# Will this change to a Trainium2 kernel pass its check?

The kernel runs 3 model parts in a row (nemotron, olmoe, olmo) on the 8 cores of one Trainium2 chip. It is written with Tile and Bass and kept as a source tree under src/, which a build step joins into one file. The check builds it, runs it in the instruction-level simulator with the race detector on, and compares the outputs with a reference. The source before the change passes.

## The change

~~~diff
--- a/src/common/stages.py
+++ b/src/common/stages.py
@@ -8,6 +8,7 @@
     "e.attend",
     "e.rows",
     "e.share",
+    "e.late",
     "e.overflow",
     "e.gather",
     "e.expand",
--- a/src/nemotron/down.py
+++ b/src/nemotron/down.py
@@ -56,6 +56,7 @@
         move_out(L, k, by_columns(L.part_right)[:, k], ps[:], L.rstd_rows[:, 0:1])
     scatter_rows(L, L.parts_right[:], L.part_right[:])
 def send_below(L):
+    below(L, (2,))
     flat = lambda tile: tile[:].rearrange("p q c -> p (q c)")
     L.xchg.scatter(flat(L.parts_below), flat(L.part_below), "R (h S a) f -> S (R h a) f", sizes={"h": 2})
 
--- a/src/nemotron/finish.py
+++ b/src/nemotron/finish.py
@@ -62,6 +62,9 @@
         open_sums(nc, [ps], lambda _: [(dense(L.sel_below[h]), x2[:, at(h, q)]) for h in range(2)])
         add_parts(L, ps, dense(rowsel), L.parts_below, L.parts_below[:, q])
         move_out(L, q, below[:, q], ps[:], L.c_own[0:TR, 2:3])
+    L.rest = right, below
+def send_rest(L):
+    right, below = L.rest
     pieces = [(lambda r: L.right[TR * r : TR * (r + 1), :], right[:])]
     for h in range(2):
         rows, first = slice(LATE * h, LATE * (h + 1)), lambda r: L.below[LATE * r : LATE * (r + 1), :]
--- a/src/nemotron/plan.py
+++ b/src/nemotron/plan.py
@@ -14,11 +14,11 @@
     "tail": Span(SIDE + 24 * KIB, 8 * KIB, "n.project", "n.finish"),
     "part": Span(MID + 54 * KIB, 9216, "n.down", "n.finish"),
     "recv": Span(R3, 4096, "n.down", "n.finish"),
-    "recv_late": Span(R2 + 6144, 5120, "n.down", "e.share"),
-    "x2_rows": Span(R2, 6144, "n.project", "e.share"),
+    "recv_late": Span(R2 + 6144, 5120, "n.down", "e.late"),
+    "x2_rows": Span(R2, 6144, "n.project", "e.late"),
     "x_rows": Span(MID + 8 * KIB, 4096, "n.finish", "n.finish"),
-    "late_rows": Span(SIDE, 5120, "e.share", "e.share"),
-    "keep": Span(R1, 4096, "n.start", "e.share"),
+    "late_rows": Span(R3 + 4096, 5120, "e.late", "e.finish"),
+    "keep": Span(R1, 4096, "n.start", "e.late"),
 }
 BANKS = {
     "warm": 7, "warm_x": 6, "warm_mix": 2, "warm_x2": 6,
--- a/src/olmoe/attend.py
+++ b/src/olmoe/attend.py
@@ -7,13 +7,13 @@
 from src.olmoe.config import D, DC, HD, HL, KT, NEG, SCORE_SCALE, T
 from src.olmoe.loads import load_rest
 def make_room(L):
-    L.st_every = L.sb.shared.tile([N_CORES, 2 * T], F32, "st_every")
+    L.st_every = L.sb.make.tile([N_CORES, 2 * T], F32, "st_every")
     return (L.st_every,)
 def start(L):
     load_rest(L)
     transpose_x(L)
     input_rms(L)
-def attend(L):
+def attend(L, meanwhile):
     L.ps_qk, L.ps_v = L.ps("qk", [T, 2, DC]), L.ps("v", [T, DC])
     L.st = L.sb.work.tile([T, 2], F32, "st")
     project(L, L.ps_qk[:, 0], "w_q")
@@ -22,12 +22,11 @@
     row_sum(L, 1)
     rotation_tables(L)
     send_row_sums(L)
-    L.xchg.settle("sum")
     rotate(L)
     project(L, L.ps_v[:], "w_v")
     value_rows(L)
     raw_scores(L)
-    keep_warm(L, 8)
+    meanwhile()
     norm_factors(L)
     keep_warm(L, 8)
     mix(L)
--- a/src/olmoe/finish.py
+++ b/src/olmoe/finish.py
@@ -7,7 +7,7 @@
     L.full = [[L.sb.full.tile([T, DT], BF16, f"full{t}{m}") for m in range(TEAM)] for t in range(2)]
     halves = [t for team in L.full for t in team]
     for t in halves:
-        L.nc.gpsimd.memset(t[:], 0.0)
+        L.nc.vector.memset(t[:], 0.0)
     return L.hid_all, *halves
 def finish(L, x_next):
     L.xchg.hand_on(x_next, slice(0, NEXT_T), L.y[0:NEXT_T, :].unsqueeze(1))
--- a/src/olmoe/plan.py
+++ b/src/olmoe/plan.py
@@ -12,7 +12,8 @@
     "work": Span(MID + 32 * KIB, 20 * KIB, "e.attend", "e.rows"),
     "part": Span(SIDE + 10 * KIB, 4096, "e.rows", "e.rows"),
     "x2_rows": Span(SIDE + 14 * KIB, 4096, "e.share", "e.share"),
-    "shared": Span(R3, 9216, "e.attend", "e.gather"),
+    "x2": Span(R3, 4096, "e.attend", "e.gather"),
+    "parts": Span(R3 + 4096, 4096, "e.attend", "e.share"),
     "hid_all": Span(SIDE + 8 * KIB, 4 * KIB, "e.gather", "e.down"),
     "full": Span(SIDE + 12 * KIB, 8 * KIB, "e.gather", "o.start"),
     "junk": Span(R4, 4096, "e.gather", "e.gather"),
--- a/src/olmoe/rows.py
+++ b/src/olmoe/rows.py
@@ -7,12 +7,13 @@
 from src.olmoe.routing import assign_slots, count_tokens, slots_on_partitions, spread_gates
 TRANSFERS = 2
 def make_room(L):
-    L.parts = L.sb.shared.tile([128, D], BF16, "parts")
-    L.x2 = L.sb.shared.tile([T, D], BF16, "x2")
+    L.parts = L.sb.parts.tile([128, D], BF16, "parts")
+    L.x2 = L.sb.x2.tile([T, D], BF16, "x2")
     return L.parts, L.x2
 def rows(L):
     L.stream.load("e_gate_1", half_loads(L, 1, "w_gate"))
     send_partial_rows(L)
+    L.xchg.settle("sum")
     spread_gates(L)
     spread_expert_gain(L)
     assign_slots(L)
--- a/src/schedule.py
+++ b/src/schedule.py
@@ -30,6 +30,7 @@
 from src.olmoe.overflow import overflow
 from src.olmoe.plan import BANKS as E_BANKS
 from src.olmoe.rows import TRANSFERS, make_room, rows, share
+WARM_X = 14
 WARM_X2 = 10
 WARM_K = 5
 def run(p):
@@ -57,7 +58,8 @@
     e_prepare.finish_constants(e)
     n_finish.fill_selectors(n)
     e.x = e.sb.x.tile([NEXT_T, NEXT_D], BF16, "e_x")
-    with n.xchg.block("sum", (*n_down.make_room(n), e.x), n_down.TRANSFERS, own_sends=True):
+    room = (*n_down.make_room(n), e.x, *e_attend.make_room(e))
+    with n.xchg.block("sum", room, n_down.TRANSFERS + 1, own_sends=True):
         n_down.send_next(n)
         n_finish.own_centers(n, e.ownsel)
         enter("n.finish")
@@ -67,29 +69,27 @@
         e_loads.load_ahead(e, n.xchg.sent(e.x))
         e_prepare.spread_input_gain(e)
         n_down.right(n)
+        keep_warm(e, WARM_X)
         enter("e.attend")
         e_attend.start(e)
-        n_down.below(n, (2,))
-        n_down.send_below(n)
+        e_attend.attend(e, lambda: n_down.send_below(n))
 def olmoe(enter, n, e, o):
-    enter("e.attend")
-    with e.xchg.block("row_sums", e_attend.make_room(e), 1, own_sends=True):
-        e_attend.attend(e)
     n_finish.store_next(n, e.x)
     enter("e.rows")
-    with e.xchg.block("rows", (*make_room(e), *n_finish.make_late_room(n)), TRANSFERS + n_finish.TRANSFERS, own_sends=True):
+    with e.xchg.block("rows", make_room(e), TRANSFERS, own_sends=True):
         rows(e)
         enter("e.share")
         share(e)
+        enter("e.late")
         n_finish.sum_rest(n, e.rowsel)
-        e.xchg.settle("row_sums")
         e.xchg.settle("rows")
     enter("e.overflow")
     overflow(e)
     keep_warm(e, WARM_X2)
     enter("e.gather")
     o.x_halves = o.sb.x_halves.tile([B, 2 * D], BF16, "x_halves")
-    with e.xchg.block("hidden", (*e_finish.make_room(e), o.x_halves), e_finish.TRANSFERS, own_sends=True):
+    room = (*e_finish.make_room(e), o.x_halves, *n_finish.make_late_room(n))
+    with e.xchg.block("hidden", room, e_finish.TRANSFERS + n_finish.TRANSFERS, own_sends=True):
         e_gather(e)
         enter("e.expand")
         e_expand(e)
@@ -101,6 +101,7 @@
         enter("e.finish")
         o_loads.load_values(o)
         e_finish.finish(e, o.x_halves)
+        n_finish.send_rest(n)
         e.xchg.settle("hidden")
         early_keys(o)
 def olmo(enter, n, e, o, p):
~~~

## Review

The diff moves late_rows to R3 plus 4096 in src/nemotron/plan.py and splits the shared span into x2 and parts in src/olmoe/plan.py. This look, from that hunk, asks which spans of the olmoe plan lie at the R regions and in which stages they live.

~~~text
$ cat -n src/olmoe/plan.py | sed -n '1,60p'
1	from src.common.arena import LOW, MID, R1, R2, R3, R4, R5, R6, SIDE, Span
2	from src.common.base import KIB
3	AREAS = {
4	    "w_qkv": Span(SIDE, 24 * KIB, "n.down", "e.attend"),
5	    "w_o": Span(SIDE + 24 * KIB, 8 * KIB, "e.attend", "e.rows"),
6	    "half_0": Span(LOW, 64 * KIB, "n.down", "e.gather"),
7	    "gate_1": Span(MID, 32 * KIB, "e.rows", "e.expand"),
8	    "up_1": Span(MID + 32 * KIB, 32 * KIB, "e.share", "e.expand"),
9	    "w_down": Span(LOW, 64 * KIB, "e.expand", "e.down"),
10	    "x": Span(R4, 4096, "n.down", "e.share"),
11	    "x_work": Span(MID, 8 * KIB, "e.attend", "e.attend"),
12	    "work": Span(MID + 32 * KIB, 20 * KIB, "e.attend", "e.rows"),
13	    "part": Span(SIDE + 10 * KIB, 4096, "e.rows", "e.rows"),
14	    "x2_rows": Span(SIDE + 14 * KIB, 4096, "e.share", "e.share"),
15	    "shared": Span(R3, 9216, "e.attend", "e.gather"),
16	    "hid_all": Span(SIDE + 8 * KIB, 4 * KIB, "e.gather", "e.down"),
17	    "full": Span(SIDE + 12 * KIB, 8 * KIB, "e.gather", "o.start"),
18	    "junk": Span(R4, 4096, "e.gather", "e.gather"),
19	    "late": Span(R2, 11 * KIB, "e.gather", "e.finish"),
20	    "y": Span(R2 + 11 * KIB, 1024, "e.down", "o.start"),
21	    "last": Span(SIDE + 20 * KIB, 2 * KIB, "e.down", "e.down"),
22	    "out": Span(R1, 4096, "e.finish", "o.start"),
23	    "over_weights": Span(SIDE, 32 * KIB, "e.overflow", "e.overflow"),
24	    "over": Span(R2, 12 * KIB, "e.overflow", "e.overflow"),
25	    "rows": Span(R4 + 4096, 5120, "n.up", "e.rows"),
26	    "make": Span(R6, 5984, "n.up", "e.share"),
27	    "const": Span(R5, 5632, "n.up", "e.finish"),
28	}
29	ATTENTION = ("ga", "xT", "g", "r", "st", "qkT", "s", "rn", "pT", "m")
30	ROWS = ("part", "gates", "gm", "slot", "put", "count", "x2")
31	EXPERTS = ("scales", "hidT", "last_rows", "by_token", "dn")
32	BANKS = {
33	    "warm": 7,
34	    "qk": 5, "v": 6, "turns": (0, 1, 2, 3, 4), **dict.fromkeys(ATTENTION + ROWS, "turns"),
35	    "over": (0, 1, 2, 3, 4), "over_out": 5,
36	    "gather": (1, 2, 3, 4), "gate": 0, "up": 5, "last": (6, 1),
37	    "tail": (2, 3, 4, 0, 1), **dict.fromkeys(EXPERTS, "tail"), "y": (5, 6),
38	}
~~~

The olmoe plan lists R3 for shared from e.attend to e.gather, and make at R6 with 5984 bytes from n.up to e.share. This look follows the diff's hunk in src/nemotron/plan.py and asks which spans lie at R1, R2 and R3 there, and which banks the delayed work uses.

~~~text
$ cat -n src/nemotron/plan.py | sed -n '1,50p'
1	from src.common.arena import LOW, MID, R1, R2, R3, SIDE, Span
2	from src.common.base import KIB
3	AREAS = {
4	    "w_up": Span(LOW, 54 * KIB, "n.start", "n.up"),
5	    "w_qkv": Span(SIDE, 30 * KIB, "n.start", "n.attend"),
6	    "w_o": Span(R3, 18 * KIB, "n.start", "n.project"),
7	    "w_down": Span(MID, 54 * KIB, "n.up", "n.down"),
8	    "x": Span(R2, 12 * KIB, "n.start", "n.attend"),
9	    "u": Span(LOW + 54 * KIB, 9984, "n.attend", "n.attend"),
10	    "work": Span(MID, 54 * KIB, "n.start", "n.project"),
11	    "mix_all": Span(MID + 54 * KIB, 9216, "n.attend", "n.project"),
12	    "x2_all": Span(LOW + 54 * KIB, 9216, "n.project", "n.up"),
13	    "norm2": Span(SIDE, 16 * KIB, "n.project", "n.up"),
14	    "tail": Span(SIDE + 24 * KIB, 8 * KIB, "n.project", "n.finish"),
15	    "part": Span(MID + 54 * KIB, 9216, "n.down", "n.finish"),
16	    "recv": Span(R3, 4096, "n.down", "n.finish"),
17	    "recv_late": Span(R2 + 6144, 5120, "n.down", "e.share"),
18	    "x2_rows": Span(R2, 6144, "n.project", "e.share"),
19	    "x_rows": Span(MID + 8 * KIB, 4096, "n.finish", "n.finish"),
20	    "late_rows": Span(SIDE, 5120, "e.share", "e.share"),
21	    "keep": Span(R1, 4096, "n.start", "e.share"),
22	}
23	BANKS = {
24	    "warm": 7, "warm_x": 6, "warm_mix": 2, "warm_x2": 6,
25	    "c_row": 6, "xT": (0, 1, 2, 3, 4, 5, 6), "b_a": 7, "tabs": 3, "rstd": 3, "rep": (0, 4),
26	    "kk": 7, "z": (5, 6, 4), "zv": 2, "kr": 2, "vp": 3, "gt": (1, 7, 3, 3),
27	    "s": (1, 0, 7), "pT": (1, 0, 7), "o": (5, 6, 3), "cb": 4,
28	    "gb2": 3, "x2": (3, 4, 6), "sums": 5, "x2_rows": (7, 0), "tot": 7,
29	    "up": (0, 1, 2, 5, 6), "down": (3, 4, 7, 6, 0, 1, 2, 5, 7), "c_own": 4, "sum": (4, 7, 6, 0), "late_sum": (5, 6, 7),
30	}
~~~

R3 holds recv until n.finish, w_down lies at MID for 54 KIB until n.down, and the down banks rotate over nine entries. The diff moves below(L, (2,)) into send_below behind most of attend; this look asks which tiles, weights and banks below and send_below touch in src/nemotron/down.py.

~~~text
$ cat -n src/nemotron/down.py | sed -n '1,66p'
1	from src.common.base import ACT, BF16
2	from src.common.norms import times
3	from src.common.token_rows import by_columns, scatter_rows
4	from src.nemotron.config import FF_T, NEXT_D, NEXT_T, T
5	from src.nemotron.loads import load_fourth
6	TRANSFERS = 4
7	def make_room(L):
8	    L.parts = L.sb.recv.tile([NEXT_T, NEXT_D], BF16, "n_parts")
9	    L.parts_right = L.sb.recv_late.tile([NEXT_T, 1024], BF16, "parts_right")
10	    L.parts_below = L.sb.recv_late.tile([NEXT_T, 3, 512], BF16, "parts_below")
11	    return L.parts, L.parts_right, L.parts_below
12	def below_columns(h, q):
13	    return 1024 * h + 512 * q if q < 2 else NEXT_D + 512 * h
14	def tile_of(L, i, column):
15	    w, at = (L.w["w_down", 0], column) if column < NEXT_D else (L.w["w_down", 1], column - NEXT_D)
16	    return w[i][:, at : at + 512]
17	def move_out(L, k, out, ps, scale):
18	    if k % 2:
19	        L.nc.scalar.activation(out=out, in_=ps, func=ACT.Copy, scale=scale)
20	    else:
21	        times(L.nc, out, ps, scale)
22	def products(L, banks, columns, tiles):
23	    for i in tiles:
24	        for ps, column in zip(banks, columns):
25	            L.nc.tensor.matmul(
26	                ps[:], lhsT=L.hid[i][:, 0:NEXT_T], rhs=tile_of(L, i, column), start=i == 0, stop=i == FF_T - 1
27	            )
28	def products_below(L, banks, qs):
29	    for i in range(FF_T):
30	        for ps, q in zip(banks, qs):
31	            for h in range(2):
32	                L.nc.tensor.matmul(
33	                    ps[64 * h : 64 * (h + 1), :], lhsT=L.hid[i][:, NEXT_T:T], rhs=tile_of(L, i, below_columns(h, q)),
34	                    start=i == 0, stop=i == FF_T - 1,
35	                )
36	def send_next(L):
37	    part, columns = L.sb.part.tile([NEXT_T, NEXT_D], BF16, "part_next"), range(0, NEXT_D, 512)
38	    banks = [L.ps("down") for _ in columns]
39	    products(L, banks, columns, range(FF_T))
40	    for k, ps in enumerate(banks):
41	        move_out(L, k, by_columns(part)[:, k], ps[:], L.rstd_rows[:, 0:1])
42	    scatter_rows(L, L.parts[:], part[:])
43	    load_fourth(L, L.xchg.sent(L.parts))
44	    L.part_below = L.sb.part.tile([NEXT_T, 3, 512], BF16, "part_below")
45	    L.part_right = L.sb.part.tile([NEXT_T, 1024], BF16, "part_right")
46	def below(L, qs):
47	    banks = [L.ps("down") for _ in qs]
48	    products_below(L, banks, qs)
49	    for q, ps in zip(qs, banks):
50	        move_out(L, q, L.part_below[:, q], ps[:], L.rstd_rows[:, 1:2])
51	def right(L):
52	    columns = (NEXT_D, NEXT_D + 512)
53	    banks = [L.ps("down") for _ in columns]
54	    products(L, banks, columns, range(FF_T))
55	    for k, ps in enumerate(banks):
56	        move_out(L, k, by_columns(L.part_right)[:, k], ps[:], L.rstd_rows[:, 0:1])
57	    scatter_rows(L, L.parts_right[:], L.part_right[:])
58	def send_below(L):
59	    flat = lambda tile: tile[:].rearrange("p q c -> p (q c)")
60	    L.xchg.scatter(flat(L.parts_below), flat(L.part_below), "R (h S a) f -> S (R h a) f", sizes={"h": 2})
~~~

In down.py, below for q equal to 2 multiplies L.hid by L.w["w_down", 1], so the late products read weights that may share bytes with attend's work span. This look, from the hunk in src/schedule.py, asks where enter changes the stage relative to below, attend and the two blocks.

~~~text
$ cat -n src/schedule.py | sed -n '33,106p'
33	WARM_X2 = 10
34	WARM_K = 5
35	def run(p):
36	    n = Layer(p, "nemotron", p.outs[0], N_BANKS, warm_cols=128)
37	    e = Layer(p, "olmoe", p.outs[1], E_BANKS)
38	    o = Layer(p, "olmo", p.outs[2], O_BANKS)
39	    nemotron(p.arena.enter, n, e)
40	    olmoe(p.arena.enter, n, e, o)
41	    olmo(p.arena.enter, n, e, o, p)
42	def nemotron(enter, n, e):
43	    enter("n.start")
44	    n_start(n)
45	    enter("n.attend")
46	    n_attend(n)
47	    enter("n.project")
48	    sent = n_project(n)
49	    enter("n.up")
50	    n_loads.load_third(n, [sent])
51	    n.c.fill_rest()
52	    e_prepare.load_small_inputs(e)
53	    e_prepare.make_constants(e)
54	    n_finish.make_selectors(n)
55	    n_expand(n)
56	    enter("n.down")
57	    e_prepare.finish_constants(e)
58	    n_finish.fill_selectors(n)
59	    e.x = e.sb.x.tile([NEXT_T, NEXT_D], BF16, "e_x")
60	    with n.xchg.block("sum", (*n_down.make_room(n), e.x), n_down.TRANSFERS, own_sends=True):
61	        n_down.send_next(n)
62	        n_finish.own_centers(n, e.ownsel)
63	        enter("n.finish")
64	        n_down.below(n, (0, 1))
65	        n_finish.open_next(n)
66	        n_finish.sum_next(n, e.x, e.rowsel)
67	        e_loads.load_ahead(e, n.xchg.sent(e.x))
68	        e_prepare.spread_input_gain(e)
69	        n_down.right(n)
70	        enter("e.attend")
71	        e_attend.start(e)
72	        n_down.below(n, (2,))
73	        n_down.send_below(n)
74	def olmoe(enter, n, e, o):
75	    enter("e.attend")
76	    with e.xchg.block("row_sums", e_attend.make_room(e), 1, own_sends=True):
77	        e_attend.attend(e)
78	    n_finish.store_next(n, e.x)
79	    enter("e.rows")
80	    with e.xchg.block("rows", (*make_room(e), *n_finish.make_late_room(n)), TRANSFERS + n_finish.TRANSFERS, own_sends=True):
81	        rows(e)
82	        enter("e.share")
83	        share(e)
84	        n_finish.sum_rest(n, e.rowsel)
85	        e.xchg.settle("row_sums")
86	        e.xchg.settle("rows")
87	    enter("e.overflow")
88	    overflow(e)
89	    keep_warm(e, WARM_X2)
90	    enter("e.gather")
91	    o.x_halves = o.sb.x_halves.tile([B, 2 * D], BF16, "x_halves")
92	    with e.xchg.block("hidden", (*e_finish.make_room(e), o.x_halves), e_finish.TRANSFERS, own_sends=True):
93	        e_gather(e)
94	        enter("e.expand")
95	        e_expand(e)
96	        o_prepare.load_small_inputs(o)
97	        o_prepare.make_constants(o)
98	        enter("e.down")
99	        o_loads.load_keys(o)
100	        e_down(e)
101	        enter("e.finish")
102	        o_loads.load_values(o)
103	        e_finish.finish(e, o.x_halves)
104	        e.xchg.settle("hidden")
105	        early_keys(o)
106	def olmo(enter, n, e, o, p):
~~~

The diff's below call reads the weights w_down and the tile hid, both named in down.py. This look asks in which area each of them is allocated in src.

~~~text
$ grep -rnE 'w_down|sb\.(make|work|x_work|rows|late_rows|late|over|keep|tail|const|x2|parts)\.tile|class Span|class Arena|L\.hid\b =' src
src/nemotron/norm1.py:28:    L.g1f = L.sb.work.tile([128, KT], F32, "g1f")
src/nemotron/norm1.py:88:    L.rope_t = L.sb.work.tile([128, 2, T], BF16, "rope_t")
src/nemotron/norm1.py:95:    L.c_bc = L.sb.work.tile([128, T], F32, "c_bc")
src/nemotron/norm1.py:96:    L.c_tok = L.sb.keep.tile([128, 2], BF16, "c_tok")
src/nemotron/down.py:15:    w, at = (L.w["w_down", 0], column) if column < NEXT_D else (L.w["w_down", 1], column - NEXT_D)
src/nemotron/config.py:22:    return {"w_q": cols, "w_k": cols, "w_v": cols, "w_o": cols, "w_up": cols, "w_down": (EVERY, None)}
src/nemotron/start.py:24:    L.idc = L.sb.work.tile([TH + 1, 2, TH], BF16, "idc")
src/nemotron/start.py:50:    L.pick = L.sb.keep.tile([128, FF_T], F32, "pick")
src/nemotron/start.py:52:    L.odd_even = L.sb.keep.tile([2 * N_CORES, 2], BF16, "odd_even")
src/nemotron/norm2.py:12:    L.g2 = L.sb.keep.tile([128, NO, N_CORES], F32, "g2")
src/nemotron/norm2.py:32:    m, v, log, std = (L.sb.keep.tile([TH, 2], F32, f"n2_{k}") for k in ("m", "v", "log", "std"))
src/nemotron/norm2.py:38:    m, v, log, L.rstd_rows = (L.sb.keep.tile([128, 2], F32, f"n2_rows_{k}") for k in ("m", "v", "log", "rstd"))
src/nemotron/project.py:14:    L.part = L.sb.keep.tile([2 * N_CORES, 2, T], BF16, "part")
src/nemotron/project.py:58:        mine = L.sb.tail.tile([n, 128 * NO], BF16, f"x2_rows_mine{k}")
src/nemotron/plan.py:7:    "w_down": Span(MID, 54 * KIB, "n.up", "n.down"),
src/nemotron/up.py:18:    L.hid = [L.sb.tail.tile([128, T], BF16, f"hid{f}") for f in range(FF_T)]
src/nemotron/finish.py:11:    nc, keep = L.nc, L.sb.keep.tile
src/nemotron/finish.py:29:    L.c_own = L.sb.keep.tile([SPREAD, 3], F32, "c_own")
src/nemotron/finish.py:52:    right = L.sb.late_rows.tile([TR, 1024], BF16, "right_rows")
src/nemotron/finish.py:53:    below = L.sb.late_rows.tile([TR, 3, 512], BF16, "below_rows")
src/nemotron/loads.py:38:    L.gb2_rows = [L.sb.work.tile([KT, 128], BF16, f"{name}_rows") for name in names]
src/nemotron/loads.py:46:    wd = L.ins["w_down"].rearrange("(i p) f -> p i f", p=128)
src/nemotron/loads.py:48:    loads, L.w["w_down", g] = cut(L.sb.w_down, f"wd{g}", wd[:, :, columns], tiles)
src/nemotron/attend.py:32:    L.x_own = L.sb.work.tile([128, 2, 384], BF16, "x_own")
src/nemotron/attend.py:39:        tile = L.sb.work.tile
src/nemotron/qkv.py:50:    L.kcs = L.sb.work.tile([128, 2, T], BF16, "kcs")
src/nemotron/qkv.py:54:    L.k_rot = L.sb.work.tile([128, 2, T], BF16, "k_rot")
src/nemotron/qkv.py:65:    L.vt = L.sb.work.tile([128, T], BF16, "vt")
src/common/arena.py:20:class Span(NamedTuple):
src/common/arena.py:60:class Arena:
src/olmoe/down.py:6:    nc, late = L.nc, L.sb.late.tile
src/olmoe/down.py:32:        add_to(L, ps_y, by_token[:, i], L.w["w_down"][XT - 1][i])
src/olmoe/down.py:56:        rhs=L.w["w_down"][XC * r + x][i], start=(i == 0), stop=(i == 3),
src/olmoe/experts.py:28:    L.hT = [L.sb.late.tile([128, 4, XC * CAP], BF16, f"hT{n}") for n in range(4)]
src/olmoe/experts.py:40:    L.rstd2 = L.sb.const.tile([T, 1], F32, "rstd2")
src/olmoe/experts.py:44:    L.x2_cols = L.sb.late.tile([T, DT], BF16, "x2_cols")
src/olmoe/experts.py:63:    nc, tile = L.nc, L.sb.late.tile
src/olmoe/routing.py:9:    every = L.sb.work.tile([T, X], F32, "gates_all")
src/olmoe/routing.py:11:    L.gates = L.sb.const.tile([T, XT + XC], F32, "gates")
src/olmoe/routing.py:15:    nc, n, work, const = L.nc, XT + XC, L.sb.work.tile, L.sb.const.tile
(85 lines in all)
~~~

The schedule showed below(n, (2,)) running after start and before attend; the other results did not show the placement rules or w_down's order in its span. This look at Arena, from that grep, asks what enter does to spans.

~~~text
$ cat -n src/common/arena.py | sed -n '1,80p'
1	from collections import Counter
2	from contextlib import contextmanager
3	from itertools import combinations
4	from types import SimpleNamespace
5	from typing import NamedTuple
6	from src.common.base import BF16, F32, KIB, bytes_of
7	from src.common.stages import STAGES
8	SBUF_BYTES = 212832
9	BANK_BYTES = 2 * KIB
10	LOW = 0
11	MID = 64 * KIB
12	SIDE = 128 * KIB
13	R0 = 160 * KIB
14	R1 = R0 + 2560
15	R2 = R1 + 4096
16	R3 = R2 + 12288
17	R4 = R3 + 9216
18	R5 = R4 + 9216
19	R6 = R5 + 5632
20	class Span(NamedTuple):
21	    at: int
22	    size: int
23	    first: str
24	    last: str
25	    def holds(self, stage):
26	        return STAGES.index(self.first) <= STAGES.index(stage) <= STAGES.index(self.last)
27	    def meets(self, other):
28	        bytes_meet = self.at < other.at + other.size and other.at < self.at + self.size
29	        return bytes_meet and (self.holds(other.first) or other.holds(self.first))
30	class Area:
31	    def __init__(self, arena, name, span):
32	        self.arena, self.name, self.span, self.next = arena, name, span, 0
33	    def tile(self, shape, dtype, name, at=None):
34	        start = self.next if at is None else at
35	        end = start + bytes_of(shape, dtype)
36	        self.next = max(self.next, end)
37	        assert end <= self.span.size, f"{self.name}: {name} ends {end - self.span.size} bytes too late"
38	        assert self.span.holds(self.arena.now), f"{self.name} is not there in {self.arena.now}"
39	        return self.arena.sbuf.tile(shape, dtype, name=name, offset=self.span.at + start)
40	    def slots(self, n, shape, dtype, name):
41	        for turn in range(1 << 30):
42	            yield self.tile(shape, dtype, name, at=turn % n * bytes_of(shape, dtype))
43	class Banks:
44	    def __init__(self, arena, plan):
45	        self.arena, self.plan, self.turns = arena, plan, Counter()
46	        for name in plan:
47	            assert isinstance(plan[name], int) or self._ring(name), f"{name} has no banks"
48	    def _ring(self, name):
49	        while isinstance(self.plan[name], str):
50	            name = self.plan[name]
51	        return name
52	    def __call__(self, name, shape=None, dtype=F32):
53	        ring = self._ring(name)
54	        bank = self.plan[ring]
55	        if not isinstance(bank, int):
56	            bank = bank[self.turns[ring] % len(bank)]
57	            self.turns[ring] += 1
58	        shape = shape or [128, BANK_BYTES // (2 if dtype == BF16 else 4)]
59	        return self.arena.psum.tile(shape, dtype, name=f"ps_{name}", offset=BANK_BYTES * bank)
60	class Arena:
61	    def __init__(self, sbuf, psum, plans):
62	        self.sbuf, self.psum, self.plans, self.now = sbuf, psum, plans, STAGES[0]
63	        spans = {f"{layer}.{name}": span for layer, plan in plans.items() for name, span in plan.items()}
64	        for name, span in spans.items():
65	            assert span.at % 32 == 0 and span.at + span.size <= SBUF_BYTES, f"{name} is outside SBUF"
66	        for (a, one), (b, other) in combinations(spans.items(), 2):
67	            assert not one.meets(other), f"{a} and {b} share bytes in one stage"
68	    def enter(self, stage):
69	        assert STAGES.index(stage) >= STAGES.index(self.now), f"{stage} comes before {self.now}"
70	        self.now = stage
71	    def areas(self, layer):
72	        return SimpleNamespace(**{k: Area(self, f"{layer}.{k}", span) for k, span in self.plans[layer].items()})
73	@contextmanager
74	def open_arena(tc, plans):
75	    with tc.tile_pool(name="sbuf", bufs=1) as sbuf, tc.psum_pool(name="psum", bufs=1) as psum:
76	        yield Arena(sbuf, psum, plans)
~~~

Arena places each tile at a fixed offset and checks spans by stage; enter frees no tile by itself. The open point is whether L.w["w_down", 1] shares bytes with attend's tiles. This look follows that grep's line 46 of src/nemotron/loads.py and asks the order and sizes of the w_down tiles.

~~~text
$ cat -n src/nemotron/loads.py | sed -n '1,62p'
1	from src.common.base import BF16, F32, N_CORES
2	from src.common.stream import Load, cut
3	from src.nemotron.config import D, FF_T, HEADS, KT, NEXT_D, ROT, T, TH, TQ, XB, XC
4	def by_partition(w):
5	    return w.rearrange("(b p c) f -> p b c f", b=XB, p=128)
6	def load_inputs(L, make_identities, ones_under):
7	    nc, ins, work = L.nc, L.ins, L.sb.work
8	    L.g1 = work.tile([128, KT], BF16, "g1")
9	    g_a = ins["g_a"][:].rearrange("(b p c) -> p b c", b=XB, p=128)
10	    L.stream.small("n_gain", [Load(L.g1, g_a, L.g1[:].rearrange("p (b c) -> p b c", b=XB))])
11	    L.x = [L.sb.x.tile([TH + 1, 2, D // XB], BF16, f"x{b}") for b in range(XB)]
12	    L.b_row = work.tile([128, D // XB], BF16, "b_row")
13	    nc.vector.memset(L.b_row[:].bitcast(F32), 0.0)
14	    make_identities(L)
15	    ones = [ones_under(L, 0, nc.vector), ones_under(L, 1, nc.gpsimd)]
16	    x = ins["x"].rearrange("(a p) (b f) -> b p a f", p=TH, b=XB)
17	    for b in range(XB):
18	        L.stream.single(Load(L.x[b], x[b], L.x[b][0:TH]), ones)
19	    L.trig = work.tile([2 * TQ, T // TQ, ROT], BF16, "trig")
20	    loads = [Load(L.b_row, ins["b_a"][:].rearrange("(b f) -> b f", b=XB), L.b_row[0:XB])]
21	    for i, name in enumerate(("cos", "sin")):
22	        loads.append(Load(L.trig, ins[name].rearrange("(q s) f -> q s f", q=TQ), L.trig[i * TQ : (i + 1) * TQ]))
23	    L.stream.small("n_vectors", loads)
24	def k_q_v(L):
25	    loads = []
26	    for name, n in (("w_k", XC), ("w_q", 4), ("w_v", XC)):
27	        for b in range(XB):
28	            some, slices = cut(L.sb.w_qkv, f"{name}{b}", by_partition(L.ins[name])[:, b], [n] * (XC // n))
29	            loads += some
30	            L.w.setdefault(name, []).extend(slices)
31	    return loads
32	def out_proj(L):
33	    wo = L.ins["w_o"].rearrange("(r h p) f -> h p r f", r=N_CORES, h=HEADS)
34	    loads, L.w["w_o"] = zip(*(cut(L.sb.w_o, f"wo{h}", wo[h], [N_CORES]) for h in range(HEADS)))
35	    return sum(loads, [])
36	def norm2_gains(L):
37	    names = ("g_m", "b_m")
38	    L.gb2_rows = [L.sb.work.tile([KT, 128], BF16, f"{name}_rows") for name in names]
39	    return [Load(t, L.ins[name][:].rearrange("(k p) -> k p", p=128)) for t, name in zip(L.gb2_rows, names)]
40	def up_proj(L, n, lo, hi):
41	    wu = L.ins["w_up"].rearrange("(r n p) f -> n p r f", r=N_CORES, n=3)
42	    loads, slices = cut(L.sb.w_up, f"wu{n}_{lo}", wu[n][:, lo:hi], [hi - lo])
43	    L.w["w_up"] |= {(n, r): one for r, one in zip(range(lo, hi), slices)}
44	    return loads
45	def down_proj(L, g):
46	    wd = L.ins["w_down"].rearrange("(i p) f -> p i f", p=128)
47	    columns, tiles = (slice(NEXT_D, D), [3, 3, 3]) if g else (slice(0, NEXT_D), [3, 3, 2, 1])
48	    loads, L.w["w_down", g] = cut(L.sb.w_down, f"wd{g}", wd[:, :, columns], tiles)
49	    return loads
50	def load_first(L):
51	    L.w = {"w_up": {}}
52	    L.stream.load("n_first", k_q_v(L) + out_proj(L) + up_proj(L, 0, 0, 2) + up_proj(L, 0, 2, 4))
53	    L.stream.load("n_gains", norm2_gains(L))
54	def load_second(L):
55	    L.stream.load("n_second", up_proj(L, 0, 4, 6) + up_proj(L, 0, 6, 7), L.xchg.sent(L.mix_all[1].tile))
56	def load_third(L, behind):
57	    cuts = [(0, 7, 8)] + [(n, r, r + 2) for n in (1, 2) for r in range(0, N_CORES, 2)]
58	    loads = sum([up_proj(L, *one) for one in cuts] + [down_proj(L, g) for g in range(2)], [])
59	    L.stream.load("n_third", loads[:-2], behind)
60	    L.last_loads = loads[-2:]
61	def load_fourth(L, behind):
62	    L.stream.load("n_fourth", L.last_loads, behind)
~~~

In loads.py group 0 is cut before group 1 from the same area, so the group 1 tiles that below reads come last in w_down's span and may meet work at MID plus 32 KiB. This look, from the attend hunk, asks which work tiles and banks precede meanwhile in attend.

~~~text
$ cat -n src/olmoe/attend.py | sed -n '1,80p'
1	from src.common.base import ACT, ALU, BF16, F32, N_CORES, bcast_lead
2	from src.common.norms import inverse_rms, inverse_sqrt, share_sums, square_sum, times, totals_along, totals_down
3	from src.common.pe import (
4	    accumulate, by_dve, in_banks, keep_warm, row_to_all, spread_rows, times_gain, transposed,
5	)
6	from src.common.softmax import exp_rows, normalize_rows
7	from src.olmoe.config import D, DC, HD, HL, KT, NEG, SCORE_SCALE, T
8	from src.olmoe.loads import load_rest
9	def make_room(L):
10	    L.st_every = L.sb.shared.tile([N_CORES, 2 * T], F32, "st_every")
11	    return (L.st_every,)
12	def start(L):
13	    load_rest(L)
14	    transpose_x(L)
15	    input_rms(L)
16	def attend(L):
17	    L.ps_qk, L.ps_v = L.ps("qk", [T, 2, DC]), L.ps("v", [T, DC])
18	    L.st = L.sb.work.tile([T, 2], F32, "st")
19	    project(L, L.ps_qk[:, 0], "w_q")
20	    row_sum(L, 0)
21	    project(L, L.ps_qk[:, 1], "w_k")
22	    row_sum(L, 1)
23	    rotation_tables(L)
24	    send_row_sums(L)
25	    L.xchg.settle("sum")
26	    rotate(L)
27	    project(L, L.ps_v[:], "w_v")
28	    value_rows(L)
29	    raw_scores(L)
30	    keep_warm(L, 8)
31	    norm_factors(L)
32	    keep_warm(L, 8)
33	    mix(L)
34	def transpose_x(L):
35	    L.xT = L.sb.x_work.tile([128, KT, T], BF16, "xT")
36	    columns = transposed(L, [L.x[:, k::KT] for k in range(KT)])
37	    in_banks(L, "xT", L.xT[:], 4, columns, BF16, times_gain(L, L.ga, 4))
38	def input_rms(L):
39	    L.rstd = L.sb.const.tile([T, 1], F32, "e_rstd")
40	    inverse_rms(L.nc, L.rstd[:], L.x[:], L.sb.x_work.tile([T, D], BF16, "sq_junk")[:], L.eps)
41	def project(L, out, name):
42	    accumulate(L.nc, out, zip((L.xT[:, i] for i in range(KT)), L.w[name]))
43	def rotation_tables(L):
44	    nc, work = L.nc, L.sb.work
45	    ps_g = L.ps("g", [T, 2 * DC])
46	    row_to_all(nc, ps_g[:], L.gqk_row[:].rearrange("o i c -> o (i c)"), L.c.ones[0:1])
47	    ps_r = L.ps("r", [T, 2, HD // 2])
48	    for i, name in enumerate(("cos", "sin")):
49	        spread_rows(nc, ps_r[:, i], L.rows[name][:].rearrange("a (j f) -> a j f", j=8), L.spread)
50	    cs = work.tile([T, 2, HD // 2], F32, "cs")
51	    nc.vector.tensor_copy(out=cs[:], in_=ps_r[:])
52	    shape = [T, 4 * HL, HD // 2]
53	    L.gc, L.gs = (work.tile(shape, F32, name) for name in ("gc", "gs"))
54	    g = ps_g[:].rearrange("p (n e) -> p n e", n=4 * HL)
55	    for out, i in ((L.gc, 0), (L.gs, 1)):
56	        nc.vector.tensor_tensor(out=out[:], in0=g, in1=bcast_lead(cs[:, i], 4 * HL), op=ALU.mult)
57	def row_sum(L, i):
58	    junk = L.sb.work.tile([T, DC], F32, f"st_junk{i}")
59	    square_sum(L.nc, L.st[:, i : i + 1], L.ps_qk[:, i], junk[:], scale=L.rstd[:])
60	def send_row_sums(L):
61	    ps = L.ps("st", [1, 2, T])
62	    for i in range(2):
63	        L.nc.tensor.matmul(ps[:, i], lhsT=L.st[:, i : i + 1], rhs=L.c.ident_f[:], start=True, stop=True)
64	    share_sums(L, L.st_every, ps[:].rearrange("o i t -> o (i t)"), L.sb.make, L.nc.scalar.copy)
65	def rotate(L):
66	    nc, work = L.nc, L.sb.work
67	    src = L.ps_qk[:].rearrange("p i c -> p (i c)")
68	    a, b = (work.tile([T, 2 * HL, 2, HD // 2], F32, f"rot_{n}") for n in "ab")
69	    for out, t in ((a, L.gc), (b, L.gs)):
70	        nc.vector.scalar_tensor_tensor(
71	            out=out[:].rearrange("p i w e -> p (i w e)"), in0=src, scalar=L.rstd[:],
72	            in1=t[:].rearrange("p n e -> p (n e)"), op0=ALU.mult, op1=ALU.mult,
73	        )
74	    L.qk = work.tile([T, 2 * HL, 2, HD // 2], BF16, "qk")
75	    nc.vector.tensor_tensor(out=L.qk[:, :, 0], in0=a[:, :, 0], in1=b[:, :, 1], op=ALU.subtract)
76	    nc.vector.tensor_tensor(out=L.qk[:, :, 1], in0=a[:, :, 1], in1=b[:, :, 0], op=ALU.add)
77	def value_rows(L):
78	    L.v = L.sb.work.tile([T, HL, HD], BF16, "e_v")
79	    L.nc.scalar.activation(
80	        out=L.v[:].rearrange("p h e -> p (h e)"), in_=L.ps_v[:], func=ACT.Copy, scale=L.rstd[:]
~~~

The attend lines show st, two st_junk tiles, cs, gc, gs, rot_a, rot_b, qk and e_v placed in work before meanwhile, while below's group 1 weights start behind group 0. This look asks where lib/concourse decides what a new tile at an overlapping offset does to an older tile still to be read.

~~~text
$ grep -rnE 'overlap|released|evict|deadlock|Deadlock|cycle' lib/concourse/tile.py
(library or docs, not printed)
~~~

That grep pointed to lib/concourse/tile.py lines 78, 93, 596, 751 to 780, 2147 and 2724; it did not decide overlapping tiles. This look asks where lib states how a tile with a fixed offset waits for or replaces an older tile.

~~~text
$ grep -rnE 'offset.*(tile|slot|older|earlier|overlap|wait)|(tile|slot)s?.*(overlap|offset)|last (use|access|reader)|after (its|the tile'"'"'s) release|released tile' lib/concourse
(library or docs, not printed)
~~~

Those lines did not show it; they pointed to lib/concourse/tensor_handle.pyi line 77 for the offset given to TilePool.tile. This look asks whether docs states what happens when a tile is placed at an offset over an older tile that a later instruction still reads.

~~~text
$ grep -rnE 'offset=|overlap|same bytes|older tile|earlier tile|released|deadlock' docs
(library or docs, not printed)
~~~

The docs grep pointed to docs/trainium-docs/programming-models/02-tile.md lines 29 to 62: tiles with offsets may overlap, and a tile's first write there waits for the last use of the tiles written before it on the same bytes. This look asks whether that wait includes readers of the old tile that come later in the program.

~~~text
$ cat -n docs/trainium-docs/programming-models/02-tile.md | sed -n '28,75p'
(library or docs, not printed)
~~~

The docs state the wait: the first write of a tile placed with offset= comes after the last use of the tiles that were written before it on the same bytes. DC and the scheduling mode were not read. What does the check report for below's weights under attend's work tiles?

## Verdict

1. The change moves below(L, (2,)) from schedule.py line 72, ahead of attend, into send_below, called after raw_scores.
2. q = 2 reads w_down group 1 (down.py 12-16). Group 0 holds 3+3+2+1 = 9 blocks of NEXT_D; part's 9216 bytes less 3072 and 2048 leave 4096 per block, so group 1 fills MID+36 to MID+54 KiB.
3. work starts at MID+32 KiB (olmoe/plan.py 12). With DC likely 256, two st_junk tiles take 2048 bytes and gc and gs 2048 each, past 4096 before cs is added; rot_a, rot_b and qk follow. So gs, rot_a, rot_b and qk lie on group 1.
4. Before, the matmuls of below stood ahead of these writes. Now they follow raw_scores, which likely needs qk, hence gc and gs. The first write of a tile placed with offset= waits for the last use of the tiles written before it on the same bytes, so these writes and below wait for each other if tensor-engine order follows the program. Span checks miss this: w_down ends at n.down.
5. x_work covers MID to MID+8 KiB, group 0 alone, so transpose_x and input_rms in start stay clear of group 1.
6. Open: scheduler reordering of below, which would break the cycle; room for st_every in make; late_rows against the olmo plan; bank 7 between warm and below; the moved settle("sum") and transfer counts. The cycle weighs most: deadlock at build.

Forecast: deadlock.

## The check

~~~text
tile_stack_nemotron_olmoe_olmo_b.py: 51 modules, 2744 lines
E   concourse.bass_interp.DeadlockException: Deadlock detected!
E   Tile wo_0_1851 (needed by I-5982, InstRemoteWaitInc from src/common/stream.py:31) is waiting for a slot of tag 'offset=155648 bytes=8192 bufs=1 align_bytes=32' of pool 'sbuf' (bufs=1); live tiles on the bytes of that tag's free slots: hid0_1300, hid1_1301, hid2_1302, hid3_1303, hid4_1304, hid5_1305, hid6_1306, hid7_1307, hid8_1308.
E   Tile gc_1958 (needed by I-1960, InstTensorTensor from src/olmoe/attend.py:55) is waiting for a slot of tag 'offset=100896 bytes=2048 bufs=1 align_bytes=32' of pool 'sbuf' (bufs=1); live tiles on the bytes of that tag's free slots: wd1_0_1154.
E   Tile e_v_1992 (needed by I-1993, InstActivation from src/olmoe/attend.py:78) is waiting for a slot of tag 'offset=110112 bytes=512 bufs=1 align_bytes=32' of pool 'sbuf' (bufs=1); live tiles on the bytes of that tag's free slots: wd1_3_1155.
E   If tiles on the same bytes must be live at the same time, give one of them other bytes, for example with offset= or a larger ring window.
Core 0 deadlocked waiting for tile slot wo_0_1851 (space=SB, bytes=1048576, tag=Some("offset=155648 bytes=8192 bufs=1 align_bytes=32_sbuf_95")) in I-5982
Core 0 deadlocked waiting for tile slot gc_1958 (space=SB, bytes=262144, tag=Some("offset=100896 bytes=2048 bufs=1 align_bytes=32_sbuf_95")) in I-1960
Core 0 deadlocked waiting for tile slot e_v_1992 (space=SB, bytes=65536, tag=Some("offset=110112 bytes=512 bufs=1 align_bytes=32_sbuf_95")) in I-1993
(cores stuck: [0]; every core's waits and its program are in check.log)
1 failed
~~~

## Finding the cause

The output shows gc and e_v waiting for wd1_0 and wd1_3, and wo_0 for the hid tiles, all read by below. Whether a cure that puts below ahead of attend meets trouble at bank 7 stays open; this look asks where keep_warm takes its bank and where it is called.

~~~text
$ grep -rnE 'keep_warm|"warm|warm_tile|def settle|def block|def scatter|\.settle\(' src
src/nemotron/norm1.py:3:from src.common.pe import keep_warm, move_scaled, row_to_all, side_by_side
src/nemotron/norm1.py:41:            keep_warm(L, 5, "warm_x")
src/nemotron/start.py:5:from src.common.pe import keep_warm
src/nemotron/start.py:16:    keep_warm(L, 76)
src/nemotron/start.py:18:    keep_warm(L, 6)
src/nemotron/project.py:2:from src.common.pe import accumulate, copy_by, keep_warm, side_by_side
src/nemotron/project.py:26:    keep_warm(L, 26)
src/nemotron/plan.py:24:    "warm": 7, "warm_x": 6, "warm_mix": 2, "warm_x2": 6,
src/nemotron/up.py:3:from src.common.pe import copy_by, keep_warm
src/nemotron/up.py:9:    keep_warm(L, 44, "warm_x2")
src/nemotron/attend.py:2:from src.common.pe import keep_warm, side_by_side
src/nemotron/attend.py:144:    keep_warm(L, 4, "warm_mix")
src/nemotron/attend.py:147:    keep_warm(L, 4, "warm_mix")
src/nemotron/attend.py:150:    keep_warm(L, 4, "warm_mix")
src/nemotron/attend.py:153:    keep_warm(L, 4, "warm_mix")
src/nemotron/attend.py:156:    keep_warm(L, 10, "warm_mix")
src/schedule.py:3:from src.common.pe import keep_warm
src/schedule.py:72:        keep_warm(e, WARM_X)
src/schedule.py:85:        e.xchg.settle("rows")
src/schedule.py:88:    keep_warm(e, WARM_X2)
src/schedule.py:105:        e.xchg.settle("hidden")
src/schedule.py:115:        keep_warm(o, WARM_K)
src/schedule.py:128:        p.settle(read=(o.row_b,), written=(o.ss_mine, o.a_mine, o.b_mine, o.z_mine, o.d_mine, o.v_new))
src/common/token_rows.py:12:def scatter_rows(L, parts, part):
src/common/layer.py:14:    def settle(self, read=(), written=()):
src/common/exchange.py:21:    def block(self, name, outs, transfers, own_sends=False):
src/common/exchange.py:32:    def settle(self, name):
src/common/exchange.py:48:    def scatter(self, dst, src, pattern=SLICES, sizes=None):
src/common/pe.py:49:def keep_warm(L, n, bank="warm", behind=None, each=lambda inst: inst):
src/olmoe/experts.py:5:from src.common.pe import in_banks, keep_warm, times_gain, transposed
src/olmoe/experts.py:22:    keep_warm(L, 46)
src/olmoe/experts.py:49:            keep_warm(L, wait)
src/olmoe/rows.py:2:from src.common.pe import accumulate, copy_by, in_banks, keep_warm
src/olmoe/rows.py:16:    L.xchg.settle("sum")
src/olmoe/rows.py:27:    keep_warm(L, 14)
src/olmoe/plan.py:34:    "warm": 7,
src/olmoe/attend.py:4:    accumulate, by_dve, in_banks, keep_warm, row_to_all, spread_rows, times_gain, transposed,
src/olmoe/attend.py:31:    keep_warm(L, 8)
src/olmo/project.py:3:from src.common.pe import accumulate, copy_by, in_banks, keep_warm, transposed
src/olmo/project.py:17:    keep_warm(L, WARM_A)
(46 lines in all)
~~~

The grep placed keep_warm at src/common/pe.py line 49 and calls, among others, at schedule.py line 72 and src/olmoe/attend.py line 31, with the banks warm and down sharing 7. It did not show the lifetime of the warm tile. This look asks whether keep_warm takes a fresh tile at each call.

~~~text
$ cat -n src/common/pe.py | sed -n '45,75p'
45	def row_to_all(nc, ps, row, ones):
46	    nc.tensor.matmul(ps, lhsT=ones, rhs=row, start=True, stop=True)
47	def spread_rows(nc, ps, rows, spread):
48	    accumulate(nc, ps, ((spread[:, j], rows[:, j]) for j in range(8)))
49	def keep_warm(L, n, bank="warm", behind=None, each=lambda inst: inst):
50	    if not n:
51	        return
52	    nc, zeros, cols = L.nc, L.c.zeros, L.warm_cols
53	    ps = L.ps(bank)
54	    if behind is not None:
55	        k = behind.shape[0]
56	        each(nc.tensor.matmul(ps[:, :8], lhsT=zeros[:k, :128], rhs=behind, start=True, stop=True))
57	    for _ in range(n):
58	        nc.tensor.matmul(ps[:, 0:cols], lhsT=zeros[:, 0:128], rhs=zeros[:, 0:cols], start=True, stop=True)
~~~

keep_warm takes a fresh tile from L.ps at each call with n above 0 and does not keep it past the call. The count of transfers and the moved settle("sum") are still unchecked. This look follows the grep to src/common/exchange.py and asks what block, settle and scatter do to semaphores and orders.

~~~text
$ cat -n src/common/exchange.py | sed -n '1,75p'
1	from contextlib import contextmanager
2	from src.common.base import GROUPS, N_CORES
3	from src.common.collect import PointToPoint
4	from src.common.order import let_go
5	SLOTS = "R p f -> S p R f"
6	STACK = "R a f -> S (R a) f"
7	SLICES = "R p S f -> S p R f"
8	COLUMNS = "R p (S f) -> S p R f"
9	TOKEN_ROWS = "R (S a) f -> S (R a) f"
10	def whole(tile):
11	    return tile[(slice(None),) * len(tile.shape)]
12	class Exchange(PointToPoint):
13	    def __init__(self, tc):
14	        self.tc, self.nc = tc, tc.nc
15	        self.cc, self.slots = None, []
16	        self.sends = {}
17	        self.landed = []
18	        self.own, self.sources = None, []
19	        self.unsettled = {}
20	    @contextmanager
21	    def block(self, name, outs, transfers, own_sends=False):
22	        with self.tc.collective(
23	            replica_groups=GROUPS, sems=transfers + own_sends, shared_outs=[whole(t) for t in outs], stream=name
24	        ) as self.cc:
25	            self.slots, self.landed = list(self.cc.sems), list(outs)
26	            self.own, self.sources = self.slots.pop() if own_sends else None, []
27	            if own_sends:
28	                self.unsettled[name] = self.cc, self.own, self.sources
29	            yield self
30	        assert not self.slots, f"{name}: {len(self.slots)} semaphores too many"
31	        self.cc = None
32	    def settle(self, name):
33	        cc, own, sources = self.unsettled.pop(name)
34	        total = len(sources) * self.nc.gpsimd.remote_dma_broadcast_local_sem_inc
35	        cc.wait_inc(own, total, acquire_for_writing=sources, block_collective=True)
36	    def slot(self):
37	        return self.slots.pop(0)
38	    def _broadcast(self, dst, src, **pattern):
39	        sem = self.slot()
40	        inc = self.cc.remote_dma_broadcast_einops(
41	            dst, src, remote_sem=sem, **pattern, **({"local_sem": self.own} if self.own else {})
42	        )
43	        self.sources.append(src)
44	        self.sends.setdefault(dst.tensor.name, []).append(self.cc.last_trigger)
45	        return self.cc.wait_inc(sem, inc, acquire=[dst])
46	    def gather(self, dst, src, pattern=SLOTS):
47	        return self._broadcast(dst, src, repeat=pattern)
48	    def scatter(self, dst, src, pattern=SLICES, sizes=None):
49	        return self._broadcast(dst, src, rearrange=pattern, sizes=sizes)
50	    def hand_on(self, x, rows, src):
51	        columns = x[rows].rearrange("t (g r f) -> t g r f", g=src.shape[1], r=N_CORES)
52	        return self.gather(columns, src, "R p g f -> S p g R f")
53	    def received(self, inst, tile):
54	        for send in self.sent(tile):
55	            let_go(self.tc, inst, send, "the receive semaphore covers the send to oneself")
56	        return inst
57	    def reader(self, tile):
58	        return lambda inst: self.received(inst, tile)
59	    def sent(self, tile):
60	        return self.sends[tile[:].tensor.name]
~~~

exchange.py showed that block takes one semaphore per transfer plus one for the block's own sends if own_sends is set, and that settle calls wait_inc on the latter with block_collective=True; nothing there ties below to send_below. Does placing below between start and attend, with send_below left in meanwhile, clear the cycle on the wd1 tiles?

The message names gc_1958 waiting for wd1_0 at offset 100896, e_v_1992 waiting for wd1_3 at 110112, and wo_0_1851 waiting for the hid tiles. MID 65536 + 36864 bytes of group 0 puts wd1_0 at 102400, inside gc's 100896 to 102944. The first write of gc (attend.py, tensor_tensor of rotation_tables) waits for the last use of wd1_0, which is among the matmuls of below for q = 2. The change put below at the head of send_below, which attend calls as meanwhile after raw_scores, while in the source before the change it stood ahead of attend, and so of rotation_tables and value_rows. The tensor engine likely keeps its matmuls in program order, so those of raw_scores, which likely need gc through qk, stand ahead of below's. The line that set it off is below(L, (2,)) in src/nemotron/down.py.

~~~diff
--- a/src/nemotron/down.py
+++ b/src/nemotron/down.py
@@ -56,7 +56,6 @@
         move_out(L, k, by_columns(L.part_right)[:, k], ps[:], L.rstd_rows[:, 0:1])
     scatter_rows(L, L.parts_right[:], L.part_right[:])
 def send_below(L):
-    below(L, (2,))
     flat = lambda tile: tile[:].rearrange("p q c -> p (q c)")
     L.xchg.scatter(flat(L.parts_below), flat(L.part_below), "R (h S a) f -> S (R h a) f", sizes={"h": 2})
 
--- a/src/schedule.py
+++ b/src/schedule.py
@@ -72,6 +72,7 @@
         keep_warm(e, WARM_X)
         enter("e.attend")
         e_attend.start(e)
+        n_down.below(n, (2,))
         e_attend.attend(e, lambda: n_down.send_below(n))
 def olmoe(enter, n, e, o):
     n_finish.store_next(n, e.x)
~~~

The build likely orders all tiles, since below then reads the wd1 tiles before gc and e_v need their bytes, as in the source before the change. The run likely passes; the order of the moved settle("sum") against other waits is the part least read.

~~~text
tile_stack_nemotron_olmoe_olmo_b.py: 51 modules, 2744 lines
Relative error of output 0 in the simulator: 6.171e-03
Relative error of output 1 in the simulator: 7.143e-03
Relative error of output 2 in the simulator: 8.687e-03
1 passed
~~~

The fix was run again with one part left out at a time (lines of the changed kernel):
- src/nemotron/down.py:59: needed; without it: E   concourse.bass_interp.DeadlockException: Deadlock detected!
- src/schedule.py:75: needed; without it: E   concourse.bass_interp.WorkerFailure: Worker process crashed during simulation: 1 (exit code 1), 2 (exit code 1), 3 (exit code 1), 4 (exit code 1), 5 (exit code 1), 6 (exit code 1), 7 (exit code 1)

## Why

The change put below(L, (2,)) into send_below (src/nemotron/down.py), which attend (src/olmoe/attend.py) calls after raw_scores. Its reads of wd1_0 and wd1_3 then stood behind the writes of gc and e_v, which share bytes with them. Per 02-tile.md, Tile holds the first write of an SBUF or PSUM tile placed with offset= until tiles written earlier on its bytes are used for the last time, auto_bufs aside. Tile's scheduler stopped at the build: gc waited for wd1_0, e_v for wd1_3, wo_0 for hid0 to hid8. With the call moved between start and attend, the check passed; with it also kept in send_below, "Deadlock detected!" came back. The runs do not isolate which wait closed the cycle. In these runs, a below for q = 2 called after raw_scores deadlocked, while a single one between start and attend held.

Read before the verdict: src/olmoe/plan.py:1-60, src/nemotron/plan.py:1-50, src/nemotron/down.py:1-66, src/schedule.py:33-106, src/common/arena.py:1-80, src/nemotron/loads.py:1-62, src/olmoe/attend.py:1-80, docs/trainium-docs/programming-models/02-tile.md:28-75.
